# Will this change to a Trainium2 kernel pass its check?

The kernel runs 4 model parts in a row (lintf, samvit, mingru, tinystar) on the 8 cores of one Trainium2 chip. It is written with Tile and Bass and kept as a source tree under src/, which a build step joins into one file. The check builds it, runs it in the instruction-level simulator with the race detector on, and compares the outputs with a reference. The source before the change passes.

## The change

~~~diff
--- a/src/common/arena.py
+++ b/src/common/arena.py
@@ -2,7 +2,7 @@
 from src.common.isa import BF16, F32
 STAGES = ("l_attend", "l_mlp", "s_attend", "s_mlp", "m_scan", "m_gates", "m_mlp", "t_attend", "t_mlp", "t_sum")
 SIZES = {
-    "const": 19968,
+    "const": 22016,
     "w1": 49152,
     "w2": 61440,
     "w3": 11264,
--- a/src/lintf/mlp.py
+++ b/src/lintf/mlp.py
@@ -49,14 +49,13 @@
     pace(p, 2, 3, t("l.xn"), h2)
     p.dve.after(here)
     return [product(p, slot, there[slot]) for slot in range(2)]
-def send(p, slot, side, part):
+def share(p, slot, side, part):
     t, bank = p.t, p.bank[PARTS[slot]]
     own = 1 - side if slot == 0 else side
     residual = t("l.x1z")[:, bass.ds(own, 1), :].rearrange("p a n -> p (a n)")
     bank.free = p.dve.after(part, p.residual, p.empty).tensor_tensor(t("l.q")[:, slot, :], bank.ap, residual, ALU.add)
-    (sent,) = exchange.swap(p, (f"q{slot}", t("l.qfar")[:, slot, :], t("l.q")[:, slot, :], bank.free))
-    return sent, [sent.there, bank.free]
-def output(p, slot, ready):
+    return f"q{slot}", t("l.qfar")[:, slot, :], t("l.q")[:, slot, :], bank.free
+def output(p, slot, swapped):
     t, s = p.t, slice(slot, slot + 1)
-    return p.dve.after(ready).tensor_tensor(t("l.y")[:, s, :], t("l.q")[:, s, :], t("l.qfar")[:, s, :], ALU.add)
+    return p.dve.after(swapped.there, swapped.ready).tensor_tensor(t("l.y")[:, s, :], t("l.q")[:, s, :], t("l.qfar")[:, s, :], ALU.add)
 
--- a/src/lintf/plan.py
+++ b/src/lintf/plan.py
@@ -1,6 +1,6 @@
 from src.common.arena import pack
 from src.common.isa import BF16, F32
-A, M, SAMVIT = "l_attend", "l_mlp", "s_mlp"
+A, M, SAMVIT, LAST = "l_attend", "l_mlp", "s_mlp", "m_mlp"
 PLAN = [
     *pack("const", 1024, (A, M), [
         ("l.wide_a", (2, 512), BF16),
@@ -18,10 +18,8 @@
         ("l.up", (128, 4, 1024), BF16),
         ("l.down", (128, 8, 512), BF16),
     ]),
-    *pack("w1", 32768, (M, SAMVIT), [
-        ("l.q", (128, 2, 512), BF16),
-        ("l.y", (128, 2, 512), BF16),
-    ]),
+    *pack("w1", 32768, (M, SAMVIT), [("l.q", (128, 2, 512), BF16)]),
+    *pack("const", 19968, (M, LAST), [("l.y", (128, 2, 512), BF16)]),
     *pack("w1", 36864, (A, M), [("l.x1z", (128, 2, 512), F32)]),
     *pack("act", 0, (A, M), [
         ("l.x", (128, 512), BF16),
--- a/src/samvit/mlp.py
+++ b/src/samvit/mlp.py
@@ -40,13 +40,12 @@
     xh = p.dve.after(xn).tensor_scalar(t("s.xh"), row, 0.5, None, ALU.mult)
     p.bank[2 * RESIDUAL].free = p.bank[2 * RESIDUAL + 1].free = xh
     return marks, xh
-def stage(p, heads, gap):
+def stage(p, heads):
     t = p.t
     p.stream.unpark("m.vec", "t.vec")
     x1 = projected(p, heads)
     spin(p, 4, 3)
     h2, xh = norm(p, x1)
-    gap()
     hid = up_gelu(p, t("s.hid"), t("s.h2T"), t("s.up"), t("s.cols"), C.BIAS_UP, (1, 7, 0), h2, [p.stream.mark("s.up0", "s.up1", "s.up2")] * 3, units=hidden(12), order=ORDER)
     roots(p)
     sent = []
--- a/src/schedule.py
+++ b/src/schedule.py
@@ -56,27 +56,23 @@
             parts = l_mlp.stage(p, l_mix.stage(p, k, q, states), lambda: s_attend.ahead(p), lambda: s_attend.prepare(p))
             norm.roots(p)
             p.dve.after(states.here)
-            rows, ready = l_mlp.send(p, 0, side, parts[0])
+            (rows,) = exchange.swap(p, l_mlp.share(p, 0, side, parts[0]))
             p.stream.through("s.up1", after=rows.ready)
-            late = lambda: rest.extend(l_mlp.send(p, 1, side, parts[1]))
             rest = []
-            qk = s_attend.stage(p, l_mlp.output(p, 0, ready), late)
+            qk = s_attend.stage(p, l_mlp.output(p, 0, rows), lambda: rest.append(l_mlp.share(p, 1, side, parts[1])))
             folds = m_windows.prepare(p)
             mT = s_scores.stage(p, qk)
-            (heads,) = exchange.swap(p, ("heads", t("s.other"), t("s.mT").rearrange("p j r -> p (j r)"), mT))
+            heads, others = exchange.swap(p, ("heads", t("s.other"), t("s.mT").rearrange("p j r -> p (j r)"), mT), rest[0])
             p.stream.through("m.wy", after=heads.ready)
             s_mlp.early(p, mT)
-            own = lambda rank: t("l.y")[:, 1 - rank // 4, :]
-            first_out = [(slots.by_rank(p.gathered["y0"]), own)]
-            other_work = lambda: rest.append(exchange.to_first(p, "y0", first_out, l_mlp.output(p, 1, rest[1])))
             p.dve.after(heads.here)
-            halves, tails = s_mlp.stage(p, heads, other_work)
+            halves, tails = s_mlp.stage(p, heads)
             p.stream.through("t.kn1", after=halves.ready)
             ready = m_windows.ahead(p)
             piece = m_windows.stage(p, folds, ready, halves.there)
             p.act.engine.preload_act_table(FN.Silu)
             pieces = exchange.gather(p, "pieces", t("m.pieces"), t("m.piece").rearrange("p k r -> p (k r)"), piece)
-            p.stream.through("m.wo1", after=[pieces.here, rows.here, rest[0].here, rest[2]])
+            p.stream.through("m.wo1", after=[pieces.here, rows.here, others.here])
             y1 = m_windows.rows(p, tails.there)
             t_query.ahead(p)
             p.dve.after(p.stream.mark("t.vec")).tensor_scalar(t("t.eighth"), t("t.rows")[0:2, :], 0.125, None, ALU.mult)
@@ -86,6 +82,8 @@
             norm.roots(p)
             trail = exchange.scatter(p, "trail", t("m.gT"), t("m.g"), g)
             p.stream.through("t.down", after=trail.ready)
+            own = lambda rank: t("l.y")[:, 1 - rank // 4, :]
+            exchange.to_first(p, "y0", [(slots.by_rank(p.gathered["y0"]), own)], l_mlp.output(p, 1, others))
             m_mlp.early(p, y1)
             t_keys.turn(p, range(5, 12), (3, 4, 5, 6))
             warm.spin(p, 1, 1)
~~~

## Review

The change moves l.y from w1 to const, moves the q1 exchange beside heads and moves the y0 exchange after trail. This look opens src/schedule.py: in which order do the stages and exchanges stand, and which waits name rest, rows and heads?

~~~text
$ cat -n src/schedule.py | sed -n '1,80p'
1	from contextlib import ExitStack
2	from src.common import consts, exchange, norm, outputs, slots, warm
3	from src.common.isa import ALU, FN
4	from src.common.program import Program
5	from src.lintf import attend as l_attend
6	from src.lintf import loads as l_loads
7	from src.lintf import mix as l_mix
8	from src.lintf import mlp as l_mlp
9	from src.lintf import plan as l_plan
10	from src.mingru import config as m_config
11	from src.mingru import loads as m_loads
12	from src.mingru import mlp as m_mlp
13	from src.mingru import plan as m_plan
14	from src.mingru import scan as m_scan
15	from src.mingru import windows as m_windows
16	from src.samvit import attend as s_attend
17	from src.samvit import loads as s_loads
18	from src.samvit import mlp as s_mlp
19	from src.samvit import plan as s_plan
20	from src.samvit import scores as s_scores
21	from src.tinystar import attend as t_attend
22	from src.tinystar import keys as t_keys
23	from src.tinystar import loads as t_loads
24	from src.tinystar import mlp as t_mlp
25	from src.tinystar import plan as t_plan
26	from src.tinystar import query as t_query
27	from src.tinystar import total as t_total
28	PLAN = [*consts.PLAN, *slots.PLAN, *l_plan.PLAN, *s_plan.PLAN, *m_plan.PLAN, *t_plan.PLAN]
29	def fill(p, core):
30	    s_small, s_weights = s_loads.batches(p, core)
31	    m_small, gates, m_wo, m_mlp_weights = m_loads.batches(p)
32	    t_small, keys, values, t_first, t_late = t_loads.batches(p, core)
33	    for small in (s_small, m_small, t_small):
34	        p.stream.park(small)
35	    for batches in (s_weights, gates, keys, m_wo, m_mlp_weights, t_first, values, t_late):
36	        p.stream.add(batches)
37	def run(tc, ins, outs):
38	    with ExitStack() as stack, tc.manual_schedule():
39	        p = Program(tc, ins, outs, PLAN, stack)
40	        t, nc = p.t, p.nc
41	        p.stream.add(l_loads.batches(p))
42	        side = nc.vector.snap(nc.vector.partition_id() // 4)
43	        p.gathered = slots.gathered(p)
44	        with p.section("stack"):
45	            p.stream.through("l.rows2")
46	            core = nc.sync.partition_id()
47	            fill(p, core)
48	            norm.roots(p)
49	            consts.make(p)
50	            nc.gpsimd.remote_dma_hostgen_rebase()
51	            k, mine = l_attend.stage(p)
52	            q, states = l_mix.summed(p, mine)
53	            s_attend.empty(p)
54	            p.stream.unpark("s.vec", "s.rows")
55	            p.stream.through("l.down1", after=states.ready)
56	            parts = l_mlp.stage(p, l_mix.stage(p, k, q, states), lambda: s_attend.ahead(p), lambda: s_attend.prepare(p))
57	            norm.roots(p)
58	            p.dve.after(states.here)
59	            rows, ready = l_mlp.send(p, 0, side, parts[0])
60	            p.stream.through("s.up1", after=rows.ready)
61	            late = lambda: rest.extend(l_mlp.send(p, 1, side, parts[1]))
62	            rest = []
63	            qk = s_attend.stage(p, l_mlp.output(p, 0, ready), late)
64	            folds = m_windows.prepare(p)
65	            mT = s_scores.stage(p, qk)
66	            (heads,) = exchange.swap(p, ("heads", t("s.other"), t("s.mT").rearrange("p j r -> p (j r)"), mT))
67	            p.stream.through("m.wy", after=heads.ready)
68	            s_mlp.early(p, mT)
69	            own = lambda rank: t("l.y")[:, 1 - rank // 4, :]
70	            first_out = [(slots.by_rank(p.gathered["y0"]), own)]
71	            other_work = lambda: rest.append(exchange.to_first(p, "y0", first_out, l_mlp.output(p, 1, rest[1])))
72	            p.dve.after(heads.here)
73	            halves, tails = s_mlp.stage(p, heads, other_work)
74	            p.stream.through("t.kn1", after=halves.ready)
75	            ready = m_windows.ahead(p)
76	            piece = m_windows.stage(p, folds, ready, halves.there)
77	            p.act.engine.preload_act_table(FN.Silu)
78	            pieces = exchange.gather(p, "pieces", t("m.pieces"), t("m.piece").rearrange("p k r -> p (k r)"), piece)
79	            p.stream.through("m.wo1", after=[pieces.here, rows.here, rest[0].here, rest[2]])
80	            y1 = m_windows.rows(p, tails.there)
~~~

The arena file sets the stages and the sizes of the memory regions, with const growing from 19968 to 22016. This look opens src/common/arena.py: how does pack place tiles, and what checks the lifetimes?

~~~text
$ cat -n src/common/arena.py | sed -n '1,80p'
1	from concourse import mybir
2	from src.common.isa import BF16, F32
3	STAGES = ("l_attend", "l_mlp", "s_attend", "s_mlp", "m_scan", "m_gates", "m_mlp", "t_attend", "t_mlp", "t_sum")
4	SIZES = {
5	    "const": 19968,
6	    "w1": 49152,
7	    "w2": 61440,
8	    "w3": 11264,
9	    "w4": 27648,
10	    "recv": 13632,
11	    "act": 22528,
12	}
13	START = {}
14	for _name, _size in SIZES.items():
15	    START[_name] = sum(SIZES[k] for k in START)
16	TOTAL = sum(SIZES.values())
17	WIDTH = {BF16: 2, F32: 4}
18	def pack(region, start, span, items):
19	    out, at = [], start
20	    for name, shape, dtype in items:
21	        free = WIDTH[dtype]
22	        for n in shape[1:]:
23	            free *= n
24	        out.append((name, START[region] + at, free, shape, dtype, (STAGES.index(span[0]), STAGES.index(span[1]))))
25	        at += (free + 31) // 32 * 32
26	    assert at <= SIZES[region], f"{region}: {at} bytes packed, {SIZES[region]} in the region"
27	    return out
28	def check(plan):
29	    assert len({p[0] for p in plan}) == len(plan), "two tensors of one name"
30	    for i, (a, at, n, _, _, span) in enumerate(plan):
31	        for b, bt, m, _, _, other in plan[:i]:
32	            if at < bt + m and bt < at + n and span[0] <= other[1] and other[0] <= span[1]:
33	                raise AssertionError(f"{a} and {b} share bytes in one stage")
34	class Arena:
35	    def __init__(self, tc, plan, stack):
36	        check(plan)
37	        nc = self.nc = tc.nc
38	        base = (nc.sbuf_base + 63) // 64 * 64
39	        pad = base - nc.sbuf_base
40	        stack.enter_context(nc.sbuf_tensor("arena", [128, TOTAL + pad], mybir.dt.uint8))
41	        self.plan = {p[0]: p for p in plan}
42	        self.base, self.placed = base, {}
43	        self.pairs = [stack.enter_context(nc.psum_tensor(f"pair{i}", [128, 2, 512], F32)) for i in range(4)]
44	    def ap(self, name):
45	        if name not in self.placed:
46	            _, at, _, shape, dtype, _ = self.plan[name]
47	            self.placed[name] = self.nc.alloc_sbuf_tensor_at(name, list(shape), dtype, offset=self.base + at)
48	        t = self.placed[name]
49	        return t[tuple(slice(None) for _ in shape_of(t))]
50	def shape_of(t):
51	    return t.shape
~~~

Schedule lines 62 to 73 showed the old second q exchange called inside s_attend.stage and y0 inside s_mlp.stage. This look reads the rest of schedule.py: what follows trail, and where is y0 consumed?

~~~text
$ cat -n src/schedule.py | sed -n '79,130p'
79	            p.stream.through("m.wo1", after=[pieces.here, rows.here, rest[0].here, rest[2]])
80	            y1 = m_windows.rows(p, tails.there)
81	            t_query.ahead(p)
82	            p.dve.after(p.stream.mark("t.vec")).tensor_scalar(t("t.eighth"), t("t.rows")[0:2, :], 0.125, None, ALU.mult)
83	            t_keys.turn(p, range(0, 5), (4, 5, 6, 7))
84	            warm.spin(p, 1, 2)
85	            g = m_scan.stage(p, pieces, ready)
86	            norm.roots(p)
87	            trail = exchange.scatter(p, "trail", t("m.gT"), t("m.g"), g)
88	            p.stream.through("t.down", after=trail.ready)
89	            m_mlp.early(p, y1)
90	            t_keys.turn(p, range(5, 12), (3, 4, 5, 6))
91	            warm.spin(p, 1, 1)
92	            y2 = m_mlp.stage(p, trail)
93	            t_query.prepare(p, pieces.here)
94	            q, k, hT = t_query.stage(p, y2)
95	            outs = [(slots.by_fours(p.gathered[name]), lambda rank, name=name: t("m." + name)) for name in ("y1", "y2")]
96	            mT = t_attend.stage(p, q, k, hT, lambda: exchange.to_first(p, "y1y2", outs, [y1, m_mlp.output(p)]))
97	            h2 = t_mlp.project(p, mT)
98	            h2s = exchange.gather(p, "h2s", t("t.h2s"), t("t.h2T").rearrange("p k r -> p (k r)"), h2)
99	            for name in ("y1", "y2"):
100	                p.foreign += [(m.sem, m.count, p.gathered[name]) for m in h2s.ready]
101	            t_mlp.rows(p)
102	            warm.spin(p, 6, 2)
103	            part = t_mlp.stage(p, h2s)
104	            shares = exchange.scatter(p, "shares", t("t.shares"), t("t.part"), part, "R p (S c) -> S p R c")
105	            exchange.gather(p, "all", t("t.all"), t("t.y"), t_total.stage(p, shares))
106	        with tc.If(core == 0):
107	            outputs.copy(p, p.outs[0], p.gathered["y0"], 8)
108	            outputs.copy(p, p.outs[1], p.gathered["y1"], 4)
109	            n = 8 * m_config.CRIT
110	            outputs.copy(p, p.outs[2][m_config.LENGTH - n :, :], p.gathered["y2"][:n, :], 3)
111	            outputs.copy(p, p.outs[2][: m_config.LENGTH - n, :], p.gathered["y2"][n:, :], 7)
112	        nc.scalar.dma_start(out=p.outs[3], in_=t("t.all").rearrange("p s c -> p (s c)"))
~~~

The arena check refuses overlapping spans only by stage labels, so the order of the late accesses rests on waits. This look opens src/common/exchange.py: what do swap, to_first, gather and scatter wait for and count?

~~~text
$ cat -n src/common/exchange.py | sed -n '1,80p'
1	from concourse.libnrt import CoreAddress, get_dma_mask_from_physical, logical_to_physical_core_id
2	from concourse.replica_groups import get_cc_xor_peer_info
3	from src.common.isa import GROUP
4	from src.common.lanes import Mark
5	CORES_PER_NODE = 128
6	TO_FIRST = 4 * 16 + 4 * 8
7	class Sent:
8	    def __init__(self, here, there, ready):
9	        self.here, self.there, self.ready = here, there, ready
10	def _semaphores(p, name):
11	    return [p.tc.alloc_semaphore(f"{name}_{end}", fresh=True) for end in ("in", "out")]
12	def _track(p, arrived, n, dst, sent, m, src, ready):
13	    p.foreign += [(arrived, n, dst), (sent, m, src)]
14	    return Sent(Mark(sent, m), Mark(arrived, n), flat(ready))
15	def flat(marks):
16	    if isinstance(marks, (list, tuple)):
17	        return [m for part in marks for m in flat(part)]
18	    return [] if marks is None else [marks]
19	def _broadcast(p, name, dst, src, ready, **how):
20	    arrived, sent = _semaphores(p, name)
21	    pool, last = p.nc.gpsimd, flat(ready)
22	    p.pool.after(last[:-1])
23	    if not p.entered:
24	        how["bir_kernel_barrier"], p.entered = GROUP, True
25	    trigger = pool.remote_dma_broadcast_einops(dst, src, remote_sem=arrived, local_sem=sent, **how)
26	    if last:
27	        trigger.wait_op(last[-1].sem, last[-1].count, "sem-ge")
28	    return _track(p, arrived, trigger.ins.remote_sem_inc(), dst, sent, pool.remote_dma_broadcast_local_sem_inc, src, ready)
29	def gather(p, name, every, mine, ready, pattern="R p f -> S p R f"):
30	    return _broadcast(p, name, every, mine, ready, repeat=pattern)
31	def scatter(p, name, out, mine, ready, pattern="R p S f -> S p R f", **sizes):
32	    return _broadcast(p, name, out, mine, ready, rearrange=pattern, sizes=sizes or None)
33	def swap(p, *sends):
34	    ends = [_semaphores(p, name) for name, *_ in sends]
35	    pool = p.nc.gpsimd
36	    for arm in pool.switch_core_id(n=CORES_PER_NODE):
37	        peer = get_cc_xor_peer_info(arm.logical, 4)
38	        for (arrived, sent), (_, theirs, mine, ready) in zip(ends, sends):
39	            for m in flat(ready):
40	                pool.wait_ge(m.sem, m.count)
41	            pool.remote_dma(theirs, mine, remote_sem=arrived, local_sem=sent, pid=peer.peer_pid, routing_id=peer.peer_routing_id, dma_engine_mask=peer.peer_dma_mask)
42	    n = bin(peer.peer_dma_mask).count("1")
43	    return [_track(p, arrived, n, theirs, sent, n, mine, ready) for (arrived, sent), (_, theirs, mine, ready) in zip(ends, sends)]
44	def share(p, name, slots, mine, ready):
45	    ends = [_semaphores(p, f"{name}{k}") for k in range(2)]
46	    pool, sent = p.nc.gpsimd, ends[0][1]
47	    for arm in pool.switch_core_id(n=CORES_PER_NODE):
48	        peer, self_ = get_cc_xor_peer_info(arm.logical, 4), CoreAddress.from_physical(logical_to_physical_core_id(arm.logical))
49	        slot = 1 - arm.logical % 8 // 4
50	        for m in flat(ready):
51	            pool.wait_ge(m.sem, m.count)
52	        for pid, rid, mask in ((peer.peer_pid, peer.peer_routing_id, peer.peer_dma_mask), (self_.pnc, self_.rid, 0xFFFF & ~peer.peer_dma_mask)):
53	            pool.remote_dma(slots[slot], mine, remote_sem=ends[slot][0], local_sem=sent, pid=pid, routing_id=rid, dma_engine_mask=mask)
54	    n = bin(peer.peer_dma_mask).count("1")
55	    p.foreign += [(ends[k][0], n, slots[k]) for k in range(2)] + [(sent, 16, mine)]
56	    return [Mark(end[0], n) for end in ends], Mark(sent, 16)
57	def to_first(p, name, pieces, ready):
58	    arrived, sent = _semaphores(p, name)
59	    pool = p.nc.gpsimd
60	    for arm in pool.switch_core_id(n=CORES_PER_NODE):
61	        rank = arm.logical % 8
62	        here, there = (logical_to_physical_core_id(k) for k in (arm.logical, arm.logical - rank))
63	        first, mask = CoreAddress.from_physical(there), get_dma_mask_from_physical(here, there)
64	        for m in flat(ready):
65	            pool.wait_ge(m.sem, m.count)
66	        for gathered, mine in pieces:
67	            pool.remote_dma(gathered[rank], mine(rank), remote_sem=arrived, local_sem=sent, pid=first.pnc, routing_id=first.rid, dma_engine_mask=mask)
68	        own = len(pieces) * bin(mask).count("1")
69	        if rank:
70	            pool.nop().then_inc(arrived, len(pieces) * TO_FIRST)
71	        if own < len(pieces) * 16:
72	            pool.nop().then_inc(sent, len(pieces) * 16 - own)
73	    for gathered, mine in pieces:
74	        p.foreign += [(arrived, len(pieces) * TO_FIRST, gathered), (sent, len(pieces) * 16, mine(0))]
75	    return Mark(sent, len(pieces) * 16)
~~~

The looks showed that Sent.here is the local count and Sent.there the arrival, and that m.wo1 lost rest[2], the y0 sent mark, at line 79. Named hazards: l.q overwritten before its late read, const overlap at 19968, Pool queue order, y0 arrival count, PSUM bank reuse. Which w1 tiles does src/mingru/plan.py place over l.q at 32768 to 34816?

~~~text
$ cat -n src/mingru/plan.py | sed -n '1,60p'
1	from src.common.arena import pack
2	from src.common.isa import BF16, F32
3	FIRST, A, G, M, T = "l_attend", "m_scan", "m_gates", "m_mlp", "t_attend"
4	PLAN = [
5	    *pack("const", 1024, ("s_attend", M), [
6	        ("m.tall", (6, 128), BF16),
7	        ("m.wide", (1, 512), BF16),
8	        ("m.rows", (1, 512), BF16),
9	        ("m.cols", (128, 15), F32),
10	        ("m.fold", (128, 64), BF16),
11	        ("m.order", (64, 40), BF16),
12	    ]),
13	    *pack("w3", 0, (FIRST, M), [
14	        ("m.wy", (128, 4, 128), BF16),
15	        ("m.wu", (128, 4, 128), BF16),
16	        ("m.wf", (128, 4, 128), BF16),
17	        ("m.wo", (128, 8, 512), BF16),
18	    ]),
19	    *pack("w1", 0, ("m_scan", M), [
20	        ("m.gate", (128, 4, 1536), BF16),
21	        ("m.up", (128, 4, 1536), BF16),
22	        ("m.down", (128, 12, 512), BF16),
23	    ]),
24	    *pack("act", 0, (A, T), [("m.y1", (64, 768), BF16)]),
25	    *pack("act", 2048, (A, M), [
26	        ("m.xq", (128, 4, 40), BF16),
27	        ("m.sq", (128, 4, 40), BF16),
28	        ("m.xg", (128, 4, 40), F32),
29	        ("m.root", (128, 40), F32),
30	        ("m.piece", (128, 4, 40), BF16),
31	    ]),
32	    *pack("act", 5120, (A, M), [
33	        ("m.th", (128, 320), F32),
34	        ("m.keep", (128, 320), F32),
35	        ("m.feed", (128, 320), F32),
36	        ("m.trail", (128, 320), F32),
37	        ("m.side", (128, 320), F32),
38	        ("m.g", (128, 8, 40), BF16),
39	    ]),
40	    *pack("act", 12288, (A, T), [
41	        ("m.sg", (128, 12, 40), F32),
42	        ("m.hid", (128, 12, 40), BF16),
43	        ("m.h2T", (128, 4, 40), BF16),
44	        ("m.yT", (128, 4, 40), BF16),
45	        ("m.y2", (40, 512), BF16),
46	    ]),
47	]
~~~

The plan file gives the offsets; the loads decide when the bytes are rewritten. This look searches src for the stream functions: where are through, add, park, unpark and mark defined, and where is m.wo1 named?

~~~text
$ grep -rnE 'def (through|add|park|unpark|mark)|m\.wo|m\.wy|t\.down|foreign' src
src/tinystar/mlp.py:33:        steps = [(t("t.hid")[:, j, :], t("t.down")[:, j, C.COLS[c]], hid[j], p.stream.mark("t.down")) for j in range(3)]
src/tinystar/plan.py:30:        ("t.down", (128, 3, 768), BF16),
src/tinystar/loads.py:45:        *[deep("wo", "w_o", k, k + 2, f"wo{k // 2}") for k in (0, 2, 4)], deep("up", "w_up", 0, 6), Batch("t.down", [(t("t.down"), plain(i("w_down")))])]
src/schedule.py:67:            p.stream.through("m.wy", after=heads.ready)
src/schedule.py:79:            p.stream.through("m.wo1", after=[pieces.here, rows.here, rest[0].here, rest[2]])
src/schedule.py:88:            p.stream.through("t.down", after=trail.ready)
src/schedule.py:100:                p.foreign += [(m.sem, m.count, p.gathered[name]) for m in h2s.ready]
src/common/stream.py:16:    def add(self, batches):
src/common/stream.py:18:    def through(self, name, after=None):
src/common/stream.py:25:    def park(self, batches):
src/common/stream.py:27:    def unpark(self, *names):
src/common/stream.py:54:    def mark(self, *names):
src/common/exchange.py:13:    p.foreign += [(arrived, n, dst), (sent, m, src)]
src/common/exchange.py:55:    p.foreign += [(ends[k][0], n, slots[k]) for k in range(2)] + [(sent, 16, mine)]
src/common/exchange.py:74:        p.foreign += [(arrived, len(pieces) * TO_FIRST, gathered), (sent, len(pieces) * 16, mine(0))]
src/common/program.py:34:            self.foreign = []
src/common/program.py:37:            for sem, count, ap in self.foreign:
src/mingru/mlp.py:31:    m = turned_product(p, bank, t("m.wo"), steps, rows, 4, [trail.there, p.stream.mark("m.wo0", "m.wo1")], onto=True)
src/mingru/plan.py:14:        ("m.wy", (128, 4, 128), BF16),
src/mingru/plan.py:17:        ("m.wo", (128, 8, 512), BF16),
src/mingru/scan.py:9:    mf, mu, my = chain(p, f, over(t("m.wf")), [pieces.there, p.stream.mark("m.wf", "m.wu", "m.wy"), [p.bank[b].free for b in (4, 5, 6)]]), chain(p, u, over(t("m.wu"))), chain(p, y, over(t("m.wy")))
~~~

The plan shows m.gate at w1 0 with 12288 bytes, m.up at 12288 and m.down from 24576 to 36864, thus m.down lies over l.q, which src/lintf/plan.py puts at 32768. The stream decides when m.down is loaded: how do through and add order loads in src/common/stream.py?

~~~text
$ cat -n src/common/stream.py | sed -n '1,70p'
1	from src.common.isa import F32
2	from src.common.lanes import Mark
3	RING = 32
4	IN_FLIGHT = 4_000_000
5	class Batch:
6	    def __init__(self, name, loads, queue="sync"):
7	        self.name, self.loads, self.queue = name, loads, queue
8	class Stream:
9	    def __init__(self, program):
10	        self.nc = program.nc
11	        self.ring = [program.tc.alloc_semaphore(f"load{i}") for i in range(RING)]
12	        self.order, self.issued, self.parked = [], 0, {}
13	        self.begin()
14	    def begin(self):
15	        self.count, self.live, self.done, self.flying = [0] * RING, {}, [], []
16	    def add(self, batches):
17	        self.order += batches
18	    def through(self, name, after=None):
19	        self.hold(after)
20	        while True:
21	            batch = self.order.pop(0)
22	            self.issue(batch)
23	            if batch.name == name:
24	                return
25	    def park(self, batches):
26	        self.parked |= {b.name: b for b in batches}
27	    def unpark(self, *names):
28	        for name in names:
29	            self.issue(self.parked.pop(name))
30	    def hold(self, marks):
31	        for mark in marks if isinstance(marks, list) else [marks]:
32	            if mark is not None:
33	                self.nc.sync.wait_ge(mark.sem, mark.count)
34	    def issue(self, batch):
35	        self.live[batch.name] = self.load(batch.loads, getattr(self.nc, batch.queue))
36	    def load(self, loads, engine):
37	        slot = self.issued % RING
38	        self.issued += 1
39	        if self.count[slot]:
40	            engine.wait_ge(self.ring[slot], self.count[slot])
41	        self.count[slot] += 16 * len(loads)
42	        mark = Mark(self.ring[slot], self.count[slot])
43	        if engine is self.nc.sync:
44	            self.make_room(sum(size_of(dst) for dst, _ in loads), mark)
45	        for dst, src in loads:
46	            engine.dma_start(out=dst, in_=src).then_inc(self.ring[slot], 16)
47	        self.done += [(mark, dst) for dst, _ in loads]
48	        return mark
49	    def make_room(self, size, mark):
50	        while self.flying and sum(n for n, _ in self.flying) + size > IN_FLIGHT:
51	            _, oldest = self.flying.pop(0)
52	            self.nc.sync.wait_ge(oldest.sem, oldest.count)
53	        self.flying.append((size, mark))
54	    def mark(self, *names):
55	        return [self.live.get(n) for n in names]
56	    def finish(self, done):
57	        for mark, ap in self.done:
58	            t = ap.tensor
59	            done.setdefault((mark.sem, mark.count), []).append(t[tuple(slice(None) for _ in t.shape)])
60	def size_of(ap):
61	    n = 4 if ap.dtype == F32 else 2
62	    for k in ap.shape:
63	        n *= k
64	    return n
~~~

The grep showed m.wo1 in schedule.py line 79 and the stream defined in src/common/stream.py. This look reads src/mingru/loads.py: in which batch order are m.wo and m.down loaded?

~~~text
$ cat -n src/mingru/loads.py | sed -n '1,60p'
1	from src.common.stream import Batch
2	from src.common.vectors import pieces, plain, tall_loads, tiled, wide_loads
3	def batches(p):
4	    i, t = (lambda n: p.ins["mingru_" + n]), p.t
5	    w = lambda name, src: Batch("m." + name, [(t("m." + name), tiled(i(src)))])
6	    def deep(name, src, tiles, step):
7	        return [Batch(f"m.{name}{k // step}", pieces(t("m." + name), plain(i(src)), k, k + step, 2)) for k in range(0, tiles, step)]
8	    vec = tall_loads([i("b_u"), i("b_f"), i("g_m")], t("m.tall")) + wide_loads([i("g_a")], t("m.wide")) + wide_loads([i("b_o")], t("m.rows"))
9	    gates = [w("wf", "w_f"), w("wu", "w_u"), w("wy", "w_y")]
10	    return [Batch("m.vec", vec, "scalar")], gates, deep("wo", "w_o", 8, 4), deep("gate", "w_mgate", 4, 2) + deep("up", "w_mup", 4, 2) + deep("down", "w_mdown", 12, 4)
~~~

mingru/loads.py and fill show m.down as three batches of four tiles, issued by the t.down call on trail.ready; m.down2 starts at 24576 plus 8 times 1024, which is 32768. The other stream waits are for ring counts and room. This look reads src/common/lanes.py: how do Lane.after and the marks create waits?

~~~text
$ cat -n src/common/lanes.py | sed -n '1,80p'
1	EPOCH = [0]
2	class Mark:
3	    def __init__(self, sem, count):
4	        self.sem, self.count, self.epoch = sem, count, EPOCH[0]
5	class Quiet:
6	    def __init__(self, lane):
7	        self.lane = lane
8	    def __getattr__(self, op):
9	        return lambda *args, **how: self.lane.issue(op, False, args, how)
10	class Lane:
11	    def __init__(self, name, engine, sem):
12	        self.name, self.engine, self.sem = name, engine, sem
13	        self.quiet = Quiet(self)
14	        self.begin()
15	    def begin(self):
16	        self.count, self.covered, self.seen, self.touched = 0, True, {}, {}
17	    def after(self, *marks):
18	        for m in marks:
19	            if isinstance(m, (list, tuple)):
20	                self.after(*m)
21	            elif m is not None and m.epoch == EPOCH[0] and self.seen.get(id(m.sem), 0) < m.count:
22	                self.engine.wait_ge(m.sem, m.count)
23	                self.seen[id(m.sem)] = m.count
24	        return self
25	    def issue(self, op, marked, args, how):
26	        for a in (*args, *how.values()):
27	            tensor = getattr(a, "tensor", None)
28	            if tensor is not None and tensor.name not in self.touched:
29	                self.touched[tensor.name] = a
30	        inst = getattr(self.engine, op)(*args, **how)
31	        self.covered = marked
32	        if not marked:
33	            return None
34	        inst.then_inc(self.sem, 1)
35	        self.count += 1
36	        return Mark(self.sem, self.count)
37	    def __getattr__(self, op):
38	        return lambda *args, **how: self.issue(op, True, args, how)
~~~

The tensor l.q slot 1 lies at 33792 to 34816, inside m.down2, and lanes.py adds only waits for given marks. This look reads src/mingru/scan.py: on which engines are the marks g made, on which trail.ready rests?

~~~text
$ cat -n src/mingru/scan.py | sed -n '1,60p'
1	from src.common.isa import ALU, FN
2	from src.common.mm import chain
3	from src.mingru import config as C
4	def stage(p, pieces, columns_ready):
5	    t, cols = p.t, p.t("m.cols")
6	    f, u, y = (p.bank[b].ap[:, 0 : C.LENGTH] for b in (4, 5, 6))
7	    x = t("m.pieces").rearrange("p r (k m j) -> p k m r j", k=4, j=4)
8	    over = lambda w: [(w[:, k, :], x[:, k, :, :, :]) for k in range(4)]
9	    mf, mu, my = chain(p, f, over(t("m.wf")), [pieces.there, p.stream.mark("m.wf", "m.wu", "m.wy"), [p.bank[b].free for b in (4, 5, 6)]]), chain(p, u, over(t("m.wu"))), chain(p, y, over(t("m.wy")))
10	    th, keep, feed, trail, side = (t("m." + n) for n in ("th", "keep", "feed", "trail", "side"))
11	    a = p.act.after(mf, columns_ready).activation(th, f, FN.Tanh, bias=cols[:, C.SHIFTED : C.SHIFTED + 1], scale=0.5)
12	    k = p.act.after(a).activation(keep, th, FN.Identity, bias=p.t("eps")[:, 2:3], scale=0.5)
13	    b = p.dve.after(a).tensor_scalar(feed, th, -0.5, 0.5, ALU.mult, ALU.add)
14	    d = p.dve.after(mu, b).scalar_tensor_tensor(feed, u, cols[:, C.BIAS_U : C.BIAS_U + 1], feed, ALU.add, ALU.mult)
15	    s = p.act.after(my).activation(side, y, FN.Silu)
16	    p.bank[4].free, p.bank[5].free, p.bank[6].free = a, d, s
17	    d = p.dve.after(k, d).tensor_tensor_scan(trail, keep, feed, 0.0, ALU.mult, ALU.add)
18	    split = lambda x, first, n: x[:, first : first + 8 * n].rearrange("p (m s j) -> p s m j", s=8, j=4)
19	    for dst, first, n in ((slice(0, C.CRIT), 8 * C.REST, C.CRIT), (slice(C.CRIT, C.ROWS), 0, C.REST)):
20	        out = t("m.g")[:, :, dst].rearrange("p s (m j) -> p s m j", j=4)
21	        m = p.dve.after(d, s).tensor_tensor(out, split(trail, first, n), split(side, first, n), ALU.mult)
22	    return m
~~~

The scan file gives g as a DVE mark at line 21, so trail.ready is a DVE count reached before the late l.q read. Lines 16 to 24 of stream.py feed batches in order. This look opens src/common/vectors.py: does pieces load the m.down tiles of a batch into tiles k to k plus step, so that m.down2 reaches l.q slot 1?

~~~text
$ cat -n src/common/vectors.py | sed -n '1,60p'
1	from src.common.isa import BF16
2	def every(step, k, start=0):
3	    return slice(start + k, start + 128 * step, step)
4	FOUR = [every(4, k) for k in range(4)]
5	SIX = [every(6, k) for k in range(6)]
6	JOINED = FOUR + [every(2, k, 512) for k in range(2)]
7	REPEATED = FOUR + [every(2, k) for k in range(2)]
8	def hidden(tiles):
9	    return [every(tiles, k) for k in range(tiles)]
10	def tiled(src, joined=False):
11	    if joined:
12	        return [src[0:512, :].rearrange("(p k) n -> p k n", k=4), src[512:768, :].rearrange("(p k) n -> p k n", k=2)]
13	    return src.rearrange("(p k) n -> p k n", p=128)
14	def pieces(tile, src, first, last, step=1):
15	    return [(tile[:, k : k + step, :], src[:, k : k + step, :]) for k in range(first, last, step)]
16	def plain(src):
17	    return src.rearrange("(k p) n -> p k n", p=128)
18	def wide_loads(vectors, stack):
19	    return [(stack[i : i + 1, : v.shape[0]], v.rearrange("(a n) -> a n", a=1)) for i, v in enumerate(vectors)]
20	def column_load(vector, columns):
21	    return columns, vector.rearrange("(p k) -> p k", p=128)
22	def tall_loads(vectors, stack):
23	    loads, at = [], 0
24	    for v in vectors:
25	        n = v.shape[0] // 128
26	        loads.append((stack[at : at + n, :], v.rearrange("(a n) -> a n", n=128)))
27	        at += n
28	    assert at == stack.shape[0]
29	    return loads
30	def columns(p, cols, parts, bank, ready, lane):
31	    dst = p.bank[bank].ap.bitcast(BF16)
32	    at, todo = 0, [(stack, s) for stack, slices in parts for s in slices]
33	    for i, (stack, s) in enumerate(todo):
34	        rows = stack.shape[0]
35	        step = rows + rows % 2
36	        lane_ = p.pe.after(ready, p.ident_ready, p.bank[bank].free)
37	        m = (lane_ if i == len(todo) - 1 else lane_.quiet).transpose(dst[:, at : at + rows], stack[:, s], p.t("ident")[:rows, :rows])
38	        at += step
39	    src = dst[:, 0:at]
40	    out = lane.after(m).copy(cols[:, 0:at], src) if lane is p.act else lane.after(m).tensor_copy(cols[:, 0:at], src)
41	    p.bank[bank].free = out
42	    return out
~~~

The vectors file shows that pieces moves step tiles a load, and src/mingru/loads.py passes 2, so m.down2 has one load for tiles 8 and 9, at 32768 to 34816, the bytes of l.q. What does the check report?

## Verdict

1. The change moves l.y to const 19968, sends q1 after heads, and puts the l.q read of output(1) and the y0 exchange behind trail. lintf/plan.py keeps l.q at w1 32768 with a span ending at s_mlp.
2. l.q against m.down: mingru/plan.py puts m.down at w1 24576, 1024 bytes a tile. Tiles 8 and 9 cover 32768 to 34816, exactly l.q. The m_scan label lets arena.check pass.
3. Before, output(1) ran inside s_mlp.stage, and line 79 made sync wait for rest[2], the y0 sent mark, before m.down could be issued.
4. Now the m.wo1 wait (line 75 of the changed source) names others.here, which covers the q1 send and not the DVE read. The t.down call issues m.down after trail.ready, which is g, a DVE mark (scan.py line 21). The read of output(1) stands after g on DVE. Ring and room waits in stream.py count loads. Nothing orders this read before the DMA write of m.down2.
5. Const: old tiles fit 19968 by the pack assertion, so l.y overlaps none.
6. Pool: heads needs mT, q1 a DVE add made earlier in s_attend.stage; y0 needs output(1), which needs the peer's q1. No cycle was found. y0 has its own fresh semaphores, same count. share frees the PSUM bank at the same point as send.
7. Step 4 weighs most and fires: data race.

Forecast: data race.

## The check

~~~text
tile_stack_lintf_samvit_mingru_tinystar.py: 46 modules, 1728 lines
E   concourse.bass_interp.WorkerRaceCondition: Worker process crashed during simulation: 1 (exit code 1), 2 (exit code 1), 3 (exit code 1), 4 (exit code 1), 5 (exit code 1), 7 (exit code 1), 8 (exit code 1)
E   Worker 1 raised bass_rust.RaceCondition: Single-core race (core 0)
E   WRITE(timed_kernel/m.down_149) without proper synchronization with prior op READ(timed_kernel/l.q_1253) which is DVE instruction #70, but this WRITE is only synchronized with DVE instructions through #69. The current op is SDMA packets on HWDGE queue of SP (qSPDynamicHW) engines 0,1,2,3,4,5,6,7,8,9,10,11,12,13,14,15 (#71 on engine 0).
E   Prior Instruction I-2997 : DVE TensorTensor wait:S[q1_in]>=8 out=[dt.bfloat16@timed_kernel/l.y_1667_set+512:[[1024, 128], [1, 512]]] in=[dt.bfloat16@timed_kernel/l.q_1253_set+512:[[1024, 128], [1, 512]], dt.bfloat16@timed_kernel/l.qfar_1255_set+512:[[1024, 128], [1, 512]]] op=AluOpType.add  update:S[lane_dve]++1 layer=timed_kernel
E   Current Instruction I-2956 :  SP DMACopy wait:S[load12]>=32 out=[dt.bfloat16@timed_kernel/m.down_149_set+4096:[[6144, 128], [512, 2], [1, 512]]] in=[dt.bfloat16@mingru_w_mdown_set+524288:[[512, 128], [65536, 2], [1, 512]]] queue=qSPDynamicHW mode=Copy oob_is_err=True cce_op=AluOpType.bypass single_packet=False ant_dge_precooked=True  update:S[load12]+=16 layer=timed_kernel
E   Prior READ AP: PhysicalAccessPattern(ap=[[1024, 128], [1, 512]], offset=512, dtype=dt.bfloat16, dynamic_ap_info=None, memref='timed_kernel/l.q_1253', memsetref='timed_kernel/l.q_1253_set', shape_register=None, bass_ap=None)
E   Current WRITE AP: PhysicalAccessPattern(ap=[[6144, 128], [512, 2], [1, 512]], offset=4096, dtype=dt.bfloat16, dynamic_ap_info=None, memref='timed_kernel/m.down_149', memsetref='timed_kernel/m.down_149_set', shape_register=None, bass_ap=None)
E   Shadow view of prior READ:497
E   Shadow view of current WRITE:1013
E   Prior Instruction Traceback:
E     File "test_sim_stack_lintf_samvit_mingru_tinystar.py", line 1161, in test_tile_stack_lintf_samvit_mingru_tinystar
E       _rtest()
E     File "test_sim_stack_lintf_samvit_mingru_tinystar.py", line 867, in test_tile_stack_lintf_samvit_mingru_tinystar
E       _ret = tile_stack_lintf_samvit_mingru_tinystar_kernel(tc, ins, outs)
E     File "src/main.py:16, in tile_stack_lintf_samvit_mingru_tinystar_kernel
E       schedule__run(tc, ins, outs)
E     File "src/schedule.py:86, in schedule__run
E       common_exchange__to_first(p, "y0", [(common_slots__by_rank(p.gathered["y0"]), own)], lintf_mlp__output(p, 1, others))
E     File "src/lintf/mlp.py:60, in lintf_mlp__output
E       return p.dve.after(swapped.there, swapped.ready).tensor_tensor(t("l.y")[:, s, :], t("l.q")[:, s, :], t("l.qfar")[:, s, :], common_isa__ALU.add)
E     File "src/common/lanes.py:38, in <lambda>
E       return lambda *args, **how: self.issue(op, True, args, how)
E     File "src/common/lanes.py:30, in issue
E       inst = getattr(self.engine, op)(*args, **how)
E   Current Instruction Traceback:
E     File "test_sim_stack_lintf_samvit_mingru_tinystar.py", line 1161, in test_tile_stack_lintf_samvit_mingru_tinystar
E       _rtest()
E     File "test_sim_stack_lintf_samvit_mingru_tinystar.py", line 867, in test_tile_stack_lintf_samvit_mingru_tinystar
E       _ret = tile_stack_lintf_samvit_mingru_tinystar_kernel(tc, ins, outs)
E     File "src/main.py:16, in tile_stack_lintf_samvit_mingru_tinystar_kernel
E       schedule__run(tc, ins, outs)
E     File "src/schedule.py:84, in schedule__run
E       p.stream.through("t.down", after=trail.ready)
E     File "src/common/stream.py:22, in through
E       self.issue(batch)
E     File "src/common/stream.py:35, in issue
E       self.live[batch.name] = self.load(batch.loads, getattr(self.nc, batch.queue))
E     File "src/common/stream.py:46, in load
E       engine.dma_start(out=dst, in_=src).then_inc(self.ring[slot], 16)
E   caused by RuntimeError: in instruction I-2956: OpDebugInfo(OpDebugInfoData { op_name: None, tensorizer_id: None, filename: Some("tile_stack_lintf_samvit_mingru_tinystar.py"), lineno: Some(149), bass_funcname: Some("common_stream__Stream.load"), kernel_name: Some("test_tile_stack_lintf_samvit_mingru_tinystar:timed_kernel"), 
E   (The other workers' errors are in this exception's `raised`, and on stderr.)
1 failed
~~~

## Finding the cause

The report names the write of m.down at offset 4096 elements, with partition stride 6144, against the DVE read of l.q slot 1, DVE number 70 while the write is ordered through 69. This look reads the changed schedule: in which lines do the t.down load and the late output stand?

~~~text
$ cat -n src/schedule.py | sed -n '56,100p'
56	            parts = l_mlp.stage(p, l_mix.stage(p, k, q, states), lambda: s_attend.ahead(p), lambda: s_attend.prepare(p))
57	            norm.roots(p)
58	            p.dve.after(states.here)
59	            (rows,) = exchange.swap(p, l_mlp.share(p, 0, side, parts[0]))
60	            p.stream.through("s.up1", after=rows.ready)
61	            rest = []
62	            qk = s_attend.stage(p, l_mlp.output(p, 0, rows), lambda: rest.append(l_mlp.share(p, 1, side, parts[1])))
63	            folds = m_windows.prepare(p)
64	            mT = s_scores.stage(p, qk)
65	            heads, others = exchange.swap(p, ("heads", t("s.other"), t("s.mT").rearrange("p j r -> p (j r)"), mT), rest[0])
66	            p.stream.through("m.wy", after=heads.ready)
67	            s_mlp.early(p, mT)
68	            p.dve.after(heads.here)
69	            halves, tails = s_mlp.stage(p, heads)
70	            p.stream.through("t.kn1", after=halves.ready)
71	            ready = m_windows.ahead(p)
72	            piece = m_windows.stage(p, folds, ready, halves.there)
73	            p.act.engine.preload_act_table(FN.Silu)
74	            pieces = exchange.gather(p, "pieces", t("m.pieces"), t("m.piece").rearrange("p k r -> p (k r)"), piece)
75	            p.stream.through("m.wo1", after=[pieces.here, rows.here, others.here])
76	            y1 = m_windows.rows(p, tails.there)
77	            t_query.ahead(p)
78	            p.dve.after(p.stream.mark("t.vec")).tensor_scalar(t("t.eighth"), t("t.rows")[0:2, :], 0.125, None, ALU.mult)
79	            t_keys.turn(p, range(0, 5), (4, 5, 6, 7))
80	            warm.spin(p, 1, 2)
81	            g = m_scan.stage(p, pieces, ready)
82	            norm.roots(p)
83	            trail = exchange.scatter(p, "trail", t("m.gT"), t("m.g"), g)
84	            p.stream.through("t.down", after=trail.ready)
85	            own = lambda rank: t("l.y")[:, 1 - rank // 4, :]
86	            exchange.to_first(p, "y0", [(slots.by_rank(p.gathered["y0"]), own)], l_mlp.output(p, 1, others))
87	            m_mlp.early(p, y1)
88	            t_keys.turn(p, range(5, 12), (3, 4, 5, 6))
89	            warm.spin(p, 1, 1)
90	            y2 = m_mlp.stage(p, trail)
91	            t_query.prepare(p, pieces.here)
92	            q, k, hT = t_query.stage(p, y2)
93	            outs = [(slots.by_fours(p.gathered[name]), lambda rank, name=name: t("m." + name)) for name in ("y1", "y2")]
94	            mT = t_attend.stage(p, q, k, hT, lambda: exchange.to_first(p, "y1y2", outs, [y1, m_mlp.output(p)]))
95	            h2 = t_mlp.project(p, mT)
96	            h2s = exchange.gather(p, "h2s", t("t.h2s"), t("t.h2T").rearrange("p k r -> p (k r)"), h2)
97	            for name in ("y1", "y2"):
98	                p.foreign += [(m.sem, m.count, p.gathered[name]) for m in h2s.ready]
99	            t_mlp.rows(p)
100	            warm.spin(p, 6, 2)
~~~

The failing pair is the load called from schedule line 84 and the output called from line 86. This look searches the log: does it print another error besides the m.down write against the l.q read?

~~~text
$ grep -rnE 'WRITE\(|READ\(|raised|without proper' check.log
478:E   Worker 1 raised bass_rust.RaceCondition: Single-core race (core 0)
479:E   WRITE(timed_kernel/m.down_149) without proper synchronization with prior op READ(timed_kernel/l.q_1253) which is DVE instruction #70, but this WRITE is only synchronized with DVE instructions through #69. The current op is SDMA packets on HWDGE queue of SP (qSPDynamicHW) engines 0,1,2,3,4,5,6,7,8,9,10,11,12,13,
523:E   (The other workers' errors are in this exception's `raised`, and on stderr.)
~~~

The listing prints one report, of worker 1 (lines 478 and 479), and it names m.down written against l.q read; the other workers' errors are not in it. The y0 exchange is now late beside y1 and y2. This look reads src/common/slots.py: where do the gathered buffers y0, y1 and y2 lie, and do they share bytes?

~~~text
$ cat -n src/common/slots.py | sed -n '1,40p'
1	from src.common.arena import pack
2	from src.common.isa import BF16
3	PLAN = pack("recv", 0, ("l_attend", "t_sum"), [
4	    ("l.shares", (128, 260), BF16),
5	    ("l.state", (128, 4, 65), BF16),
6	    ("l.h2s", (128, 2, 512), BF16),
7	    ("l.qfar", (128, 2, 512), BF16),
8	    ("s.other", (128, 384), BF16),
9	    ("s.halves0", (128, 512), BF16),
10	    ("s.halves1", (128, 256), BF16),
11	    ("m.pieces", (128, 8, 160), BF16),
12	    ("m.gT", (128, 8, 40), BF16),
13	    ("t.h2s", (128, 8, 72), BF16),
14	    ("t.shares", (96, 8, 96), BF16),
15	]) + pack("const", 5504, ("l_attend", "t_sum"), [("t.all", (96, 8, 96), BF16)])
16	OUTPUTS = {"y0": (1024, 512), "y1": (512, 768), "y2": (320, 512)}
17	def gathered(p):
18	    return {n: p.nc.dram_tensor("gathered_" + n, list(s), BF16)[:, :] for n, s in OUTPUTS.items()}
19	def by_rank(gathered):
20	    return gathered.rearrange("(r p) f -> r p f", r=8)
21	def by_fours(gathered):
22	    return gathered.rearrange("(m r j) f -> r m j f", r=8, j=4)
~~~

The slots file gives y0, y1 and y2 separate DRAM tensors, so the late y0 exchange shares no bytes with the others. The printed report names one pair of accesses. Does the check pass once the t.down load also waits for the mark of the late output, with the y0 exchange left behind trail?

The report names the SP queue's write of m.down at element 4096, which is tile 8 of 512 elements, against DVE instruction 70, the add that reads l.q slot 1. At 1024 bytes a tile, tiles 8 and 9 of m.down cover w1 32768 to 34816, the bytes of l.q. The change moved l_mlp.output(p, 1, others) to schedule.py line 86, after g on DVE. Line 84 issues the m.down loads on trail.ready, which is g, and the write is ordered through DVE instruction 69. The change also took rest[2], the y0 sent mark, out of the wait for m.wo1 at line 75; others.here, which stands there in place of rest[0].here, covers the q1 send and not the DVE add, so the load may overwrite l.q first.

~~~diff
--- a/src/schedule.py
+++ b/src/schedule.py
@@ -81,9 +81,10 @@
             g = m_scan.stage(p, pieces, ready)
             norm.roots(p)
             trail = exchange.scatter(p, "trail", t("m.gT"), t("m.g"), g)
-            p.stream.through("t.down", after=trail.ready)
+            y0 = l_mlp.output(p, 1, others)
+            p.stream.through("t.down", after=[*trail.ready, y0])
             own = lambda rank: t("l.y")[:, 1 - rank // 4, :]
-            exchange.to_first(p, "y0", [(slots.by_rank(p.gathered["y0"]), own)], l_mlp.output(p, 1, others))
+            exchange.to_first(p, "y0", [(slots.by_rank(p.gathered["y0"]), own)], y0)
             m_mlp.early(p, y1)
             t_keys.turn(p, range(5, 12), (3, 4, 5, 6))
             warm.spin(p, 1, 1)
~~~

The check likely passes. The SP queue waits for the DVE count of the late add before it issues the m.down loads, so the write of m.down is ordered behind the read of l.q. The order on DVE and on Pool stays as in the change, and no cycle is expected.

~~~text
tile_stack_lintf_samvit_mingru_tinystar.py: 46 modules, 1729 lines
Relative error of output 0 in the simulator: 3.418e-03
Relative error of output 1 in the simulator: 4.466e-03
Relative error of output 2 in the simulator: 5.445e-03
Relative error of output 3 in the simulator: 6.453e-03
1 passed
~~~

The fix was run again with one part left out at a time (lines of the changed kernel):
- src/schedule.py:84: needed; without it: E   NameError: name 'y0' is not defined
- src/schedule.py:86: needed; without it: E   concourse.bass_interp.WorkerRaceCondition: Worker process crashed during simulation: 1 (exit code 1), 2 (exit code 1), 3 (exit code 1), 4 (exit code 1), 5 (exit code 1), 6 (exit code 1), 7 (exit c

## Why

In src/lintf/plan.py l.q lies at w1 32768 to 34816, the bytes of tiles 8 and 9 of m.down. The change moved the DVE add that reads l.q slot 1 behind g, while the t.down call on the SP queue waited for trail.ready, which is g. The check raised RaceCondition: the m.down write was synchronized through DVE instruction 69, and the read was 70. Adding the add's mark to that wait, with the y0 exchange still after trail, passed. The runs do not isolate dropping y0's sent mark from moving the add.

In these runs the m.down load failed when the l.q add stood behind g on DVE and the load awaited g but not that add; it held with the add ahead of g and y0's sent mark awaited, or with the add's own mark awaited.

Read before the verdict: src/schedule.py:1-80, src/common/arena.py:1-80, src/schedule.py:79-130, src/common/exchange.py:1-80, src/mingru/plan.py:1-60, src/common/stream.py:1-70, src/mingru/loads.py:1-60, src/common/lanes.py:1-80, src/mingru/scan.py:1-60, src/common/vectors.py:1-60.
